# Will this change to a Trainium2 kernel pass its check?

The kernel runs 3 model parts in a row (sana, mpt1b, qwenmoe) on the 8 cores of one Trainium2 chip. It is written with Tile and Bass and kept as a source tree under src/, which a build step joins into one file. The check builds it, runs it in the instruction-level simulator with the race detector on, and compares the outputs with a reference. The source before the change passes.

## The change

~~~diff
--- a/src/common/softmax.py
+++ b/src/common/softmax.py
@@ -1,10 +1,14 @@
 from src.common.base import ACTF, ALU, AXIS, F32, P
-def rows(kn, out, scores):
-    nc = kn.nc
-    top, total = kn.tile("m_max", [P, 1], F32), kn.tile("m_sum", [P, 1], F32)
-    nc.vector.reduce_max(out=top[:], in_=scores, axis=AXIS)
-    nc.vector.tensor_scalar(out=top[:], in0=top[:], scalar1=-1.0, scalar2=None, op0=ALU.mult)
-    nc.scalar.activation(out=out, in_=scores, func=ACTF.Exp, bias=top[:], accum_out=total[:])
-    nc.vector.reciprocal(out=total[:], in_=total[:])
-    nc.vector.tensor_scalar(out=out, in0=out, scalar1=total[:], scalar2=None, op0=ALU.mult)
+def rows(kn, pairs):
+    nc, stats = kn.nc, []
+    for _, scores in pairs:
+        top, total = kn.tile("m_max", [P, 1], F32), kn.tile("m_sum", [P, 1], F32)
+        nc.vector.reduce_max(out=top[:], in_=scores, axis=AXIS)
+        nc.vector.tensor_scalar(out=top[:], in0=top[:], scalar1=-1.0, scalar2=None, op0=ALU.mult)
+        stats.append((top, total))
+    for (out, scores), (top, total) in zip(pairs, stats):
+        nc.scalar.activation(out=out, in_=scores, func=ACTF.Exp, bias=top[:], accum_out=total[:])
+    for (out, _), (_, total) in zip(pairs, stats):
+        nc.vector.reciprocal(out=total[:], in_=total[:])
+        nc.vector.tensor_scalar(out=out, in0=out, scalar1=total[:], scalar2=None, op0=ALU.mult)
 
--- a/src/common/stream.py
+++ b/src/common/stream.py
@@ -30,13 +30,15 @@
     def hold(self, *event):
         hold(self.kn, self.nc.sync, self.kn[("event", *event)], "loads keep clear of the exchange")
 class Weights:
-    def __init__(self, kn, name, cuts, columns):
-        self.cuts, self.tiles = list(zip(cuts, cuts[1:])), []
+    def __init__(self, kn, name, cuts, columns, many=1):
+        self.cuts, self.tiles, self.many = list(zip(cuts, cuts[1:])), [], many
         for i, (a, b) in enumerate(self.cuts):
-            self.tiles.append(kn.arena.tile(name, [P, b - a, columns], BF16, part=i, at=a * columns * 2))
+            shape = [P, many, b - a, columns] if many > 1 else [P, b - a, columns]
+            self.tiles.append(kn.arena.tile(name, shape, BF16, part=i, at=a * columns * 2 * many))
         kn.kept[name] = self
     def __getitem__(self, k):
-        return next(t[:, k - a, :] for (a, b), t in zip(self.cuts, self.tiles) if a <= k < b)
+        t, a = next((t, a) for (a, b), t in zip(self.cuts, self.tiles) if a <= k < b)
+        return t[:, :, k - a, :] if self.many > 1 else t[:, k - a, :]
     def pieces(self, loads):
         return [(t, list(loads(a, b, t))) for (a, b), t in zip(self.cuts, self.tiles)]
 def piece(tile, *loads):
--- a/src/mpt1b/attend.py
+++ b/src/mpt1b/attend.py
@@ -15,27 +15,29 @@
 def slope_rows(kn):
     row = kn.keep("slope_row", [ROWS, HEADS, P], BF16)
     kn.nc.vector.tensor_copy(out=row[:], in_=kn["slope"][:].unsqueeze(2).to_broadcast([ROWS, HEADS, P]))
-def scores(kn, s, h):
-    nc, n = kn.nc, (s + 1) * P
-    sc = kn.psum("aux", [P, n], F32)
-    nc.tensor.matmul(sc[:], lhsT=kn["m_qt", s][:, h, :], rhs=kn["m_kt"][:, h, 0:n], start=True, stop=False)
-    nc.tensor.matmul(sc[:], lhsT=kn["slope_row"][:, h, :], rhs=kn["place"][:].rearrange("p a b -> p (a b)")[:, 0:n], start=False, stop=False)
-    nc.tensor.matmul(sc[:, n - P : n], lhsT=kn.const.ident[:], rhs=kn.const.causal[:], start=False, stop=True)
-    p = kn.tile("m_p", [P, n], BF16)
-    softmax.rows(kn, p[:], sc[:])
-    return p
-def values(kn, s, h, p, out):
-    ps = transpose.blocks(kn, p, s + 1)
-    pt = kn.tile("m_pt", [P, s + 1, P], BF16)
-    kn.evac.copy(pt[:], ps[:], ("act", "dve")[h])
-    for r in range(s + 1):
-        v = kn["m_v"][:, r, h * P : (h + 1) * P]
-        kn.nc.tensor.matmul(out, lhsT=v, rhs=pt[:, r, :], start=r == 0, stop=r == s)
-def send_mix(kn, s, ps):
-    acc = kn.psum("acc", [P, HEADS, P], F32)
+def scores(kn, s):
+    nc, n, pairs = kn.nc, (s + 1) * P, []
+    for h in range(HEADS):
+        sc = kn.psum("aux", [P, n], F32)
+        nc.tensor.matmul(sc[:], lhsT=kn["m_qt", s][:, h, :], rhs=kn["m_kt"][:, h, 0:n], start=True, stop=False)
+        nc.tensor.matmul(sc[:], lhsT=kn["slope_row"][:, h, :], rhs=kn["place"][:].rearrange("p a b -> p (a b)")[:, 0:n], start=False, stop=False)
+        nc.tensor.matmul(sc[:, n - P : n], lhsT=kn.const.ident[:], rhs=kn.const.causal[:], start=False, stop=True)
+        pairs.append((kn.tile("m_p", [P, n], BF16)[:], sc[:]))
+    softmax.rows(kn, pairs)
+    return [p for p, _ in pairs]
+def turn(kn, s, ps):
+    out = []
     for h, p in enumerate(ps):
-        values(kn, s, h, p, acc[:, h, :])
-    mix = kn.tile("m_cols", [P, HEADS, P], BF16)
+        turned, pt = transpose.blocks(kn, p, s + 1), kn.tile("m_pt", [P, s + 1, P], BF16)
+        kn.evac.copy(pt[:], turned[:], ("act", "dve")[h])
+        out.append(pt)
+    return out
+def send_mix(kn, s, pts):
+    acc, mix = kn.psum("acc", [P, HEADS, P], F32), kn.tile("m_cols", [P, HEADS, P], BF16)
+    for h, pt in enumerate(pts):
+        for r in range(s + 1):
+            v = kn["m_v"][:, r, h * P : (h + 1) * P]
+            kn.nc.tensor.matmul(acc[:, h, :], lhsT=v, rhs=pt[:, r, :], start=r == 0, stop=r == s)
     kn.evac.copy(mix[:], acc[:], "act")
     send(kn, ("m_mix", s), kn["g0"][:, s], mix)
 
--- a/src/mpt1b/loads.py
+++ b/src/mpt1b/loads.py
@@ -4,12 +4,14 @@
 from src.mpt1b.config import COLS, D, KT, UP
 def flat(run):
     return run.rearrange("p k n -> p (k n)")
-def spread(kn, layer, name, cuts):
-    w = kn.ins[f"{layer}_w_{name}"][:, :].rearrange("(p k) n -> p k n", k=KT)
-    return Weights(kn, f"{layer}_{name}", cuts, COLS).pieces(lambda a, b, t: [(flat(t[:]), flat(w[:, a:b, :]))])
-def qkv(kn, layer="mpt1b", step=2):
-    cuts = range(0, KT + 1, step)
-    return [piece for pieces in zip(*(spread(kn, layer, n, cuts) for n in "qkv")) for piece in pieces]
+def spread(kn, name, sources, cuts):
+    ws, many = [kn.ins[s][:, :].rearrange("(p k) n -> p k n", k=KT) for s in sources], len(sources)
+    def loads(a, b, t):
+        return [(flat(t[:, i] if many > 1 else t[:]), flat(w[:, a:b, :])) for i, w in enumerate(ws)]
+    return Weights(kn, name, cuts, COLS, many).pieces(loads)
+def qkv(kn, cuts=(0, 8, KT)):
+    pieces = spread(kn, "mpt1b_qk", ["mpt1b_w_q", "mpt1b_w_k"], cuts), spread(kn, "mpt1b_v", ["mpt1b_w_v"], cuts)
+    return [piece for both in zip(*pieces) for piece in both]
 def output(kn):
     src = k_major(kn.ins["mpt1b_w_o"][:, :])
     return Weights(kn, "mpt1b_o", (0, 8, KT), COLS).pieces(lambda a, b, t: [(t[:], src[:, a:b, :])])
--- a/src/mpt1b/norms.py
+++ b/src/mpt1b/norms.py
@@ -21,8 +21,10 @@
     return scaled(kn, "x3", s, kn["x3"][:, s, 0:COLS], 0)
 def send_first(kn, s, h):
     send_scaled(kn, "h1", s, h)
-def send_second(kn, s):
-    send_scaled(kn, "m_h2", s, scaled(kn, "m_x2", s, kn["m_x2", s][:], 1))
+def second(kn, s):
+    return scaled(kn, "m_x2", s, kn["m_x2", s][:], 1)
+def send_second(kn, s, h):
+    send_scaled(kn, "m_h2", s, h)
 def moments(kn, key, s):
     return late_mean.moments(kn, "late_mv", key, s, EPS, shift(kn, key, s))
 
--- a/src/mpt1b/oproj.py
+++ b/src/mpt1b/oproj.py
@@ -11,5 +11,6 @@
     kn.kept["event", "m_o", s] = accumulate(kn, [kn["g0"][:, s, k, :] for k in range(KT)], [(acc[:], [w[k] for k in range(KT)])])
     x2 = kn["m_x2", s][:]
     kn.nc.vector.tensor_tensor(out=x2, in0=kn["x3"][:, s, 0:COLS], in1=acc[:], op=ALU.add)
-    norm.send_stats(kn, ("m_x2", s), x2)
+def send_stats(kn, s):
+    norm.send_stats(kn, ("m_x2", s), kn["m_x2", s][:])
 
--- a/src/mpt1b/plan.py
+++ b/src/mpt1b/plan.py
@@ -1,12 +1,12 @@
 ROWS = 16 * 256 * 2
 PLACES = {
-    "mpt1b_q": ("r3", 0, 1), "mpt1b_k": ("r3", ROWS, 1), "mpt1b_v": ("r3", 2 * ROWS, 1), "mpt1b_o": ("r4", 0, 1),
+    "mpt1b_qk": ("r3", 0, 1), "mpt1b_v": ("r3", 2 * ROWS, 1), "mpt1b_o": ("r4", 0, 1),
     "mpt_up": ("r1", 0, 1), "mpt_down0": ("x", 0, 1), "mpt_down1": ("r2", 0, 1),
     "m_qk": ("b", 0, 2), "m_v": ("b", 2048, 1), "m_kt": ("b", 3584, 1), "m_qt": ("b", 5120, 3), "m_p": ("b", 6656, 4), "m_pt": ("b", 9728, 2),
     "m_hid": ("b", 0, 2), "m_hid_t": ("b", 4096, 2), "m_part": ("r4", 0, 2),
     "m_x2": ("c", 0, 1), "y1": ("b", 9728, 3), "m_rows": ("kt", 4096, 2), "m_cols": ("kt", 0, 7),
     "slope": ("con", 1952, 1), "slope_row": ("con", 1984, 1), "place": ("con", 2496, 1),
     "m_max": ("con", 3264, 4), "m_sum": ("con", 3392, 4), "m_rstd": ("d", 576, 10), "late_mv": ("con", 3520, 6), "m_g_a_col": ("con", 3840, 1), "m_g_m_col": ("con", 3872, 1), "m_up_g": ("a", 0, 1),
-    "qkv_g": ("a", 1024, 1), "m_free": ("a", 4096, 2), "gains": ("d", 1152, 1),
+    "qkv_g": ("a", 1024, 1), "m_free": ("a", 4096, 2), "m_rq": ("con", 1568, 3), "gains": ("d", 1152, 1),
 }
 
--- a/src/mpt1b/qkv.py
+++ b/src/mpt1b/qkv.py
@@ -6,27 +6,34 @@
 def prepare(kn):
     kn.keep("m_v", [P, SLOTS, COLS], BF16)
     kn.keep("m_kt", [P, HEADS, SLOTS * P], BF16)
-def begin(kn, s):
-    accs = [kn.psum("acc", [P, COLS], F32) for _ in range(3)]
-    kn.kept["event", "m_begin", s] = multiply(kn, s, accs, range(KT // 2))
+def begin(kn, s, between=lambda: None):
+    accs = kn.psum("acc", [P, 2, COLS], F32), kn.psum("acc", [P, COLS], F32)
+    multiply(kn, s, accs, range(KT // 4))
+    between()
+    kn.kept["event", "m_begin", s] = multiply(kn, s, accs, range(KT // 4, KT // 2))
     return accs
 def multiply(kn, s, accs, ks):
-    weights = [[kn[f"mpt1b_{n}"][k] for k in ks] for n in "qkv"]
-    outs = [(a[:], w) for a, w in zip(accs, weights)]
+    outs = [(a[:], [kn[n][k] for k in ks]) for a, n in zip(accs, ("mpt1b_qk", "mpt1b_v"))]
     return accumulate(kn, [kn["g1"][:, s, k, :] for k in ks], outs, first=ks[0] == 0, last=ks[-1] == KT - 1)
+def moments(kn, s):
+    kn.kept["moments", s] = mean, r = norms.moments(kn, "x3", s)
+    rq = kn.keep("m_rq", [P, 1], F32, slot=s)
+    kn.nc.vector.tensor_scalar(out=rq[:], in0=r, scalar1=SCALE, scalar2=None, op0=ALU.mult)
 def finish(kn, s, accs):
     kn.kept["event", "m_qkv", s] = multiply(kn, s, accs, range(KT // 2, KT))
-    mean, r = norms.moments(kn, "x3", s)
-    qk, rq = kn.tile("m_qk", [P, 2 * COLS], BF16), kn.tile("rstd", [P, 1], F32)
-    kn.nc.vector.tensor_scalar(out=rq[:], in0=r, scalar1=SCALE, scalar2=None, op0=ALU.mult)
-    outs = (qk[:, 0:COLS], rq[:]), (qk[:, COLS:], r), (kn["m_v"][:, s, :], r)
-    for i, (out, by) in enumerate(outs):
-        t = kn.tile("m_free", [P, COLS], F32)
-        late_mean.without_mean(kn, t[:], accs[i][:], mean, kn["qkv_g"][:, i, :])
-        kn.evac.scale(out, t[:], by, "act")
+    mean, r = kn["moments", s]
+    g, qk, v = kn["qkv_g"], kn.tile("m_qk", [P, 2 * COLS], BF16), kn["m_v"][:, s, :]
+    for acc, sums, outs in ((accs[0], g[:, 0:2, :], ((qk[:, 0:COLS], kn["m_rq", s][:]), (qk[:, COLS:], r))), (accs[1], g[:, 2:3, :], ((v, r),))):
+        t = kn.tile("m_free", [P, 2 * COLS], F32)
+        n = len(outs) * COLS
+        flat = acc[:].rearrange("p a b -> p (a b)") if len(outs) > 1 else acc[:]
+        late_mean.without_mean(kn, t[:, 0:n], flat, mean, sums.rearrange("p a b -> p (a b)"))
+        for i, (out, by) in enumerate(outs):
+            kn.evac.scale(out, t[:, i * COLS : (i + 1) * COLS], by, "act")
     return qk
 def sums(kn, n):
-    return late_mean.sums(kn, kn["m_g_a_col"], [P] * KT, [kn[f"mpt1b_{n}"][k] for k in range(KT)])
+    weights = [kn["mpt1b_v"][k] if n == "v" else kn["mpt1b_qk"][k][:, "qk".index(n), :] for k in range(KT)]
+    return late_mean.sums(kn, kn["m_g_a_col"], [P] * KT, weights)
 def spread_sums(kn, n, columns):
     out = kn.kept.get("qkv_g") or kn.keep("qkv_g", [P, 3, COLS], F32)
     late_mean.spread(kn, out[:, "qkv".index(n), :], columns, 0, "act")
--- a/src/qwenmoe/attend.py
+++ b/src/qwenmoe/attend.py
@@ -1,5 +1,5 @@
 from src.common.base import ACTF, ALU, AXIS, BF16, F32, P
-from src.qwenmoe import keys, scratch
+from src.qwenmoe import keys, loads, scratch
 from src.qwenmoe.config import HEADS, PAIRS, PAST, SCALE, SEQS
 from src.qwenmoe.qkv import split
 NEW = PAST
@@ -39,11 +39,11 @@
     dve.tensor_copy(out=pt, in_=ps[:])
     v = scratch.view(kn, "qkv")[:, 2 * HEADS :, :].rearrange("e h b -> e (h b)")
     dve.tensor_tensor(out=fresh, in0=v, in1=new[:], op=ALU.mult)
-    acc, cache = kn.psum("acc", [P, PAIRS], F32), kn["values"]
+    acc = kn.psum("acc", [P, PAIRS], F32)
     for h in range(HEADS):
         for b in range(SEQS):
             at = slice(h * SEQS + b, h * SEQS + b + 1)
             for j in range(2):
-                pe.matmul(acc[:, at], lhsT=cache[:, b * HEADS + h, j, :], rhs=pt[:, j, at], start=j == 0, stop=j == 1)
+                pe.matmul(acc[:, at], lhsT=loads.value(kn, b, h, j), rhs=pt[:, j, at], start=j == 0, stop=j == 1)
     dve.tensor_tensor(out=scratch.view(kn, "mix").rearrange("e h b -> e (h b)"), in0=fresh, in1=acc[:], op=ALU.add)
 
--- a/src/qwenmoe/loads.py
+++ b/src/qwenmoe/loads.py
@@ -3,16 +3,20 @@
 from src.common.stream import Weights
 from src.mpt1b import loads as mpt_loads
 from src.qwenmoe.config import D, E, HEADS, PAIRS
-def qkv(kn):
-    return mpt_loads.qkv(kn, "qwenmoe", 4)
+def qkv(kn, cuts=(0, 4, 8, 12, 16)):
+    made = [mpt_loads.spread(kn, f"qwenmoe_{n}", [f"qwenmoe_w_{n}"], cuts) for n in "qkv"]
+    return [piece for pieces in zip(*made) for piece in pieces]
 def output(kn):
     src = k_major(kn.ins["qwenmoe_w_o"][:, :])
     return Weights(kn, "q_wo", (0, 1, 2), D).pieces(lambda a, b, t: [(t[:], src[:, a:b, :])])
-def values(kn, step=4):
-    t = kn.keep("values", [P, PAIRS, 2, E], BF16)
-    view = t[:].rearrange("p (b h) j e -> p b h j e", h=HEADS)
+def values(kn, i, step=4):
+    n = PAIRS // HEADS // 2
+    t = kn.kept["values", i] = kn.arena.tile("values", [P, n, HEADS, 2, E], BF16, part=i, at=i * n * HEADS * 2 * E * 2)
     src = kn.ins["qwenmoe_v_past"][:, :, :, :].rearrange("b h (p j) e -> p b h j e", j=2)
-    return [(t, [(view[:, b : b + step], src[:, b : b + step]) for b in range(0, PAIRS // HEADS, step)])]
+    return t, [(t[:, b : b + step], src[:, n * i + b : n * i + b + step]) for b in range(0, n, step)]
+def value(kn, b, h, j):
+    n = PAIRS // HEADS // 2
+    return kn["values", b // n][:, b % n, h, j, :]
 def small(kn):
     raw, half = kn.keep("q_vec_rows", [8, P], BF16), E // 2
     out = [(raw[2 * i : 2 * i + 2, :], kn.ins[f"qwenmoe_b_{n}"][:].rearrange("(h e) -> h e", e=E)) for i, n in enumerate("qkv")]
--- a/src/schedule.py
+++ b/src/schedule.py
@@ -65,10 +65,10 @@
         mixes[s - 1] = mix.mix(kn, s - 1, qkv.turn_queries(kn, qs[s - 1]))
     mix.send_mix(kn, 2, mix.turn_mix(kn, mixes[2]))
     mixes[3] = mix.mix(kn, 3, qkv.turn_queries(kn, qs[3]))
-    weights = mpt_loads.qkv(kn, step=8)
-    kn.stream.load(weights[:3])
+    weights = mpt_loads.qkv(kn)
+    kn.stream.load(weights[:2])
     kn.stream.hold("q", 3)
-    kn.stream.load(weights[3:])
+    kn.stream.load(weights[2:])
     h = None
     for s in range(3):
         oproj.project_out(kn, s)
@@ -104,49 +104,62 @@
 def mpt1b(kn, last):
     mpt_qkv.prepare(kn)
     mpt_oproj.prepare(kn)
-    accs, ps = {0: mpt_qkv.begin(kn, 0)}, {}
+    qk, ps, pts = {}, {}, {}
+    def turn_qk(s):
+        mpt_qkv.turn_qk(kn, s, qk[s])
+    accs = mpt_qkv.begin(kn, 0)
     kn.stream.hold("m_begin", 0)
     early, late = mpt_loads.down(kn)
     kn.stream.load(mpt_loads.output(kn) + mpt_loads.up(kn) + early[:2], limit=4096)
-    qk = {0: mpt_qkv.finish(kn, 0, accs[0])}
+    mpt_qkv.moments(kn, 0)
+    qk[0] = mpt_qkv.finish(kn, 0, accs)
     attend.slope_rows(kn)
-    accs[1] = mpt_qkv.begin(kn, 1)
-    def attend_to(s):
-        mpt_qkv.turn_qk(kn, s, qk[s])
-        ps[s] = [attend.scores(kn, s, h) for h in range(2)]
-    attend_to(0)
-    qk[1] = mpt_qkv.finish(kn, 1, accs[1])
-    accs[2] = mpt_qkv.begin(kn, 2)
-    attend.send_mix(kn, 0, ps[0])
-    attend_to(1)
-    qk[2] = mpt_qkv.finish(kn, 2, accs[2])
-    attend.send_mix(kn, 1, ps[1])
+    mpt_qkv.moments(kn, 1)
+    accs = mpt_qkv.begin(kn, 1, lambda: turn_qk(0))
+    ps[0] = attend.scores(kn, 0)
+    qk[1] = mpt_qkv.finish(kn, 1, accs)
+    mpt_qkv.moments(kn, 2)
+    pts[0] = attend.turn(kn, 0, ps[0])
+    accs = mpt_qkv.begin(kn, 2, lambda: turn_qk(1))
+    attend.send_mix(kn, 0, pts[0])
+    ps[1] = attend.scores(kn, 1)
+    qk[2] = mpt_qkv.finish(kn, 2, accs)
+    pts[1] = attend.turn(kn, 1, ps[1])
+    turn_qk(2)
+    attend.send_mix(kn, 1, pts[1])
     mix.send_mix(kn, 3, last)
-    attend_to(2)
+    ps[2] = attend.scores(kn, 2)
     mpt_oproj.project(kn, 0)
-    attend.send_mix(kn, 2, ps[2])
-    norms.send_second(kn, 0)
+    h = norms.second(kn, 0)
+    mpt_oproj.send_stats(kn, 0)
+    pts[2] = attend.turn(kn, 2, ps[2])
+    norms.send_second(kn, 0, h)
+    attend.send_mix(kn, 2, pts[2])
     mpt_oproj.project(kn, 1)
+    h = norms.second(kn, 1)
+    mpt_oproj.send_stats(kn, 1)
     oproj.project_out(kn, 3)
+    normal = up.scaled(kn, 3)
+    oproj.send_stats(kn, 3)
+    norms.send_second(kn, 1, h)
     columns = mpt_mlp.sums(kn, 0)
-    norms.send_second(kn, 1)
+    up.send_normal(kn, 3, normal)
     mpt_mlp.spread_sums(kn, 0, columns)
     columns = mpt_mlp.sums(kn, 1)
-    up.send_normal(kn, 3, up.scaled(kn, 3))
-    oproj.send_stats(kn, 3)
     mpt_mlp.spread_sums(kn, 1, columns)
     hs = {0: mpt_mlp.up(kn, 0)}
     mpt_oproj.project(kn, 2)
+    h = norms.second(kn, 2)
+    mpt_oproj.send_stats(kn, 2)
     hidden = up.up(kn, 3)
-    norms.send_second(kn, 2)
-    hs[1] = mpt_mlp.up(kn, 1)
+    norms.send_second(kn, 2, h)
+    hs[1] = mpt_mlp.up(kn, 1, lambda: mpt_mlp.turn_hidden(kn, 0, hs[0]))
     up.send_hidden(kn, 3, hidden)
     kn.stream.hold("m_up", 0)
     kn.stream.load(early[2:] + late, limit=4096)
     kn.stream.load((keys.load(kn, i) for i in range(3)), limit=2048)
     kn.stream.load(q_loads.small(kn))
     kn.stream.load(q_loads.qkv(kn), limit=2048)
-    mpt_mlp.turn_hidden(kn, 0, hs[0])
     mpt_mlp.down(kn, 0)
     mpt_mlp.turn_hidden(kn, 1, hs[1])
     kn.ex.settle(1)
@@ -157,26 +170,32 @@
     down.send_rows(kn, (1, 2))
     q_qkv.prepare(kn)
     down.down(kn, 3)
-    kn.stream.load(q_loads.values(kn))
+    kn.stream.load([q_loads.values(kn, 0)], limit=2048)
 def last(kn):
-    hidden = mpt_mlp.up(kn, 2, lambda: out.reduce(kn, 0))
-    q_norm.send_normal(kn, q_norm.normal(kn))
+    normal = []
+    def begin():
+        out.reduce(kn, 0)
+        normal.append(q_norm.normal(kn))
+    hidden = mpt_mlp.up(kn, 2, begin)
+    q_norm.send_normal(kn, *normal)
     down.send_rows(kn, (3,))
     out.send_rows(kn, (0,))
     for i in range(3, 6):
         keys.turn(kn, i)
     kn.stream.load((keys.load(kn, i) for i in range(6, 8)), limit=2048)
-    mpt_mlp.turn_hidden(kn, 2, hidden)
-    mpt_mlp.down(kn, 2, 0)
-    products = q_qkv.project(kn)
+    kn.stream.hold("arrived", "q_h", 0)
+    kn.stream.load([q_loads.values(kn, 1)], limit=2048)
     kn.stream.load(q_loads.output(kn), limit=4096)
     for s in range(4):
         down.store(kn, s)
+    mpt_mlp.turn_hidden(kn, 2, hidden)
+    out.reduce(kn, 1)
+    mpt_mlp.down(kn, 2, 0)
+    products = q_qkv.project(kn)
     q_qkv.scale(kn, *products)
     for i in range(6, keys.CHUNKS):
         keys.turn(kn, i, "act")
     q_qkv.rotate(kn)
-    out.reduce(kn, 1)
     q_attend.columns(kn)
     scores = q_attend.rows(kn)
     out.send_rows(kn, (1,))
~~~

## Review

The change regroups the weights, the softmax and the order of src/schedule.py. The question: what do lines 81 to 160 of src/schedule.py do before the change, and in which order are its steps called?

~~~text
$ cat -n src/schedule.py | sed -n '81,160p'
81	    columns = up.sums(kn)
82	    up.send_normal(kn, 2, h)
83	    up.spread_sums(kn, columns)
84	    for s in range(3):
85	        hidden = up.up(kn, s)
86	        if s:
87	            up.send_hidden(kn, s - 1, h)
88	        h = hidden
89	    columns = {"q": mpt_qkv.sums(kn, "q")}
90	    up.send_hidden(kn, 2, h)
91	    columns["k"] = mpt_qkv.sums(kn, "k")
92	    for s in range(3):
93	        down.down(kn, s)
94	        if s:
95	            norms.send_first(kn, s - 1, h)
96	        h = norms.first(kn, s)
97	        down.send_stats(kn, s)
98	    columns["v"] = mpt_qkv.sums(kn, "v")
99	    norms.send_first(kn, 2, h)
100	    down.send_rows(kn, (0,))
101	    for n, c in columns.items():
102	        mpt_qkv.spread_sums(kn, n, c)
103	    return last
104	def mpt1b(kn, last):
105	    mpt_qkv.prepare(kn)
106	    mpt_oproj.prepare(kn)
107	    accs, ps = {0: mpt_qkv.begin(kn, 0)}, {}
108	    kn.stream.hold("m_begin", 0)
109	    early, late = mpt_loads.down(kn)
110	    kn.stream.load(mpt_loads.output(kn) + mpt_loads.up(kn) + early[:2], limit=4096)
111	    qk = {0: mpt_qkv.finish(kn, 0, accs[0])}
112	    attend.slope_rows(kn)
113	    accs[1] = mpt_qkv.begin(kn, 1)
114	    def attend_to(s):
115	        mpt_qkv.turn_qk(kn, s, qk[s])
116	        ps[s] = [attend.scores(kn, s, h) for h in range(2)]
117	    attend_to(0)
118	    qk[1] = mpt_qkv.finish(kn, 1, accs[1])
119	    accs[2] = mpt_qkv.begin(kn, 2)
120	    attend.send_mix(kn, 0, ps[0])
121	    attend_to(1)
122	    qk[2] = mpt_qkv.finish(kn, 2, accs[2])
123	    attend.send_mix(kn, 1, ps[1])
124	    mix.send_mix(kn, 3, last)
125	    attend_to(2)
126	    mpt_oproj.project(kn, 0)
127	    attend.send_mix(kn, 2, ps[2])
128	    norms.send_second(kn, 0)
129	    mpt_oproj.project(kn, 1)
130	    oproj.project_out(kn, 3)
131	    columns = mpt_mlp.sums(kn, 0)
132	    norms.send_second(kn, 1)
133	    mpt_mlp.spread_sums(kn, 0, columns)
134	    columns = mpt_mlp.sums(kn, 1)
135	    up.send_normal(kn, 3, up.scaled(kn, 3))
136	    oproj.send_stats(kn, 3)
137	    mpt_mlp.spread_sums(kn, 1, columns)
138	    hs = {0: mpt_mlp.up(kn, 0)}
139	    mpt_oproj.project(kn, 2)
140	    hidden = up.up(kn, 3)
141	    norms.send_second(kn, 2)
142	    hs[1] = mpt_mlp.up(kn, 1)
143	    up.send_hidden(kn, 3, hidden)
144	    kn.stream.hold("m_up", 0)
145	    kn.stream.load(early[2:] + late, limit=4096)
146	    kn.stream.load((keys.load(kn, i) for i in range(3)), limit=2048)
147	    kn.stream.load(q_loads.small(kn))
148	    kn.stream.load(q_loads.qkv(kn), limit=2048)
149	    mpt_mlp.turn_hidden(kn, 0, hs[0])
150	    mpt_mlp.down(kn, 0)
151	    mpt_mlp.turn_hidden(kn, 1, hs[1])
152	    kn.ex.settle(1)
153	    for i in range(3):
154	        keys.turn(kn, i)
155	    kn.stream.load((keys.load(kn, i) for i in range(3, 6)), limit=2048)
156	    mpt_mlp.down(kn, 1)
157	    down.send_rows(kn, (1, 2))
158	    q_qkv.prepare(kn)
159	    down.down(kn, 3)
160	    kn.stream.load(q_loads.values(kn))
~~~

Hazards to settle: PSUM banks for accs of [P, 2, COLS], bytes of m_rq at con 1568, m_free doubled at a 4096, values split into parts, and exchange order with a new hold on ("arrived", "q_h", 0). The question: which files define psum, tile, hold and the arena?

~~~text
$ grep -rnE '^ *(def|class) ' src/common
src/common/transpose.py:2:def blocks(kn, src, n, rows=P, ways=1):
src/common/norm.py:2:def send_stats(kn, key, x, rows=slice(0, P)):
src/common/norm.py:9:def moments(kn, stats, n=P):
src/common/norm.py:13:def rstd(kn, out, var, eps):
src/common/norm.py:16:def root(kn, out, x):
src/common/norm.py:18:def gathered(kn, key, n=P):
src/common/norm.py:20:def gathered_into(kn, out, key):
src/common/rank0.py:6:def engines(chip):
src/common/rank0.py:8:def send(kn, parts, buffers):
src/common/base.py:10:def width(shape, dtype):
src/common/arena.py:4:class Arena:
src/common/arena.py:5:    def __init__(self, tc, stack, regions, places, banks):
src/common/arena.py:12:    def tile(self, name, shape, dtype, part=None, at=0):
src/common/arena.py:19:    def psum(self, tag, shape, dtype):
src/common/split.py:5:def main_cols(pid):
src/common/split.py:7:def tail_cols(pid):
src/common/split.py:9:def own(rank, n):
src/common/split.py:12:def k_major(w):
src/common/stream.py:5:def cut(src, limit):
src/common/stream.py:8:class Stream:
src/common/stream.py:9:    def __init__(self, kn):
src/common/stream.py:12:    def load(self, pieces, queue=None, limit=LONG, depth=RING):
src/common/stream.py:26:    def small(self, pieces):
src/common/stream.py:30:    def hold(self, *event):
src/common/stream.py:32:class Weights:
src/common/stream.py:33:    def __init__(self, kn, name, cuts, columns):
src/common/stream.py:38:    def __getitem__(self, k):
src/common/stream.py:40:    def pieces(self, loads):
src/common/stream.py:42:def piece(tile, *loads):
src/common/order.py:3:def hold(kn, engine, event, reason):
src/common/order.py:5:def free(kn, later, earlier, reason):
src/common/evac.py:3:class Evac:
src/common/evac.py:4:    def __init__(self, nc):
src/common/evac.py:6:    def pick(self, n, engine=None):
src/common/evac.py:11:    def copy(self, out, in_, engine=None):
src/common/evac.py:15:    def relu(self, out, in_, engine=None):
src/common/evac.py:19:    def scale(self, out, in_, by, engine=None):
src/common/evac.py:23:    def affine(self, out, in_, by, plus, engine=None):
src/common/rows.py:4:def spread(dst, src, partitions=P):
src/common/rows.py:6:class OwnRows:
(81 lines in all)
~~~

The list names src/common/arena.py as the home of tile and psum. The question: how does the arena place a tile, a part and a PSUM tag?

~~~text
$ cat -n src/common/arena.py | sed -n '1,60p'
1	import concourse.bass as bass
2	from src.common.base import width
3	BANK = 2048
4	class Arena:
5	    def __init__(self, tc, stack, regions, places, banks):
6	        self.start, at = {}, 0
7	        for name, size in regions.items():
8	            self.start[name], at = (at, size), at + size
9	        self.places, self.banks = places, banks
10	        self.sbuf = stack.enter_context(tc.sbuf_pool(name="arena", bufs=1))
11	        self.bank = stack.enter_context(tc.tile_pool(name="banks", bufs=1, space=bass.MemoryType.PSUM))
12	    def tile(self, name, shape, dtype, part=None, at=0):
13	        region, offset, bufs = self.places[name]
14	        start, size = self.start[region]
15	        slot = -(-width(shape, dtype) // 32) * 32
16	        assert offset + at + bufs * slot <= size, f"{name}: {offset + at} + {bufs} x {slot} bytes in {region} of {size}"
17	        tag = name if part is None else f"{name}_{part}"
18	        return self.sbuf.tile(shape, dtype, name=tag, tag=tag, bufs=bufs, offset=start + offset + at)
19	    def psum(self, tag, shape, dtype):
20	        first, bufs = self.banks[tag]
21	        assert width(shape, dtype) <= BANK, f"{tag}: {shape} is more than a bank"
22	        return self.bank.tile(shape, dtype, name=tag, tag=tag, bufs=bufs, offset=first * BANK)
~~~

The arena gives each name a fixed region offset, with regions, places and banks passed in; lines 13 to 18 of src/common/arena.py place a part at offset plus at, with the assertion on size. The question: where are the places, regions and banks written for the whole of src/?

~~~text
$ grep -rnE 'PLACES|REGIONS|BANKS|Arena\(|^    "[a-z]|"x": |"con"' src
src/mpt1b/plan.py:2:PLACES = {
src/mpt1b/plan.py:3:    "mpt1b_q": ("r3", 0, 1), "mpt1b_k": ("r3", ROWS, 1), "mpt1b_v": ("r3", 2 * ROWS, 1), "mpt1b_o": ("r4", 0, 1),
src/mpt1b/plan.py:4:    "mpt_up": ("r1", 0, 1), "mpt_down0": ("x", 0, 1), "mpt_down1": ("r2", 0, 1),
src/mpt1b/plan.py:5:    "m_qk": ("b", 0, 2), "m_v": ("b", 2048, 1), "m_kt": ("b", 3584, 1), "m_qt": ("b", 5120, 3), "m_p": ("b", 6656, 4), "m_pt": ("b", 9728, 2),
src/mpt1b/plan.py:6:    "m_hid": ("b", 0, 2), "m_hid_t": ("b", 4096, 2), "m_part": ("r4", 0, 2),
src/mpt1b/plan.py:7:    "m_x2": ("c", 0, 1), "y1": ("b", 9728, 3), "m_rows": ("kt", 4096, 2), "m_cols": ("kt", 0, 7),
src/mpt1b/plan.py:8:    "slope": ("con", 1952, 1), "slope_row": ("con", 1984, 1), "place": ("con", 2496, 1),
src/mpt1b/plan.py:9:    "m_max": ("con", 3264, 4), "m_sum": ("con", 3392, 4), "m_rstd": ("d", 576, 10), "late_mv": ("con", 3520, 6), "m_g_a_col": ("con", 3840, 1), "m_g_m_col": ("con", 3872, 1), "m_up_g": ("a", 0, 1),
src/mpt1b/plan.py:10:    "qkv_g": ("a", 1024, 1), "m_free": ("a", 4096, 2), "gains": ("d", 1152, 1),
src/main.py:19:        kn = Kernel(tc, ins, outs, Arena(tc, stack, memory.REGIONS, memory.PLACES, memory.BANKS))
src/qwenmoe/scratch.py:4:    "qkv": ("g1", 0, (128, 6, 16), F32), "split": ("g1", 384, (128, 2, 64), BF16), "direct": ("g1", 640, (128, 64), F32),
src/qwenmoe/scratch.py:5:    "turned": ("g1", 896, (128, 4, 16), F32), "q": ("g1", 1152, (128, 32), BF16), "product": ("g1", 1216, (128, 32), F32),
src/qwenmoe/scratch.py:6:    "product2": ("g1", 1344, (128, 2, 32), BF16), "scores2": ("g1", 1472, (128, 2, 2, 32), BF16), "pt": ("g1", 1728, (128, 2, 32), BF16),
src/qwenmoe/scratch.py:7:    "mix": ("g1", 1856, (128, 2, 16), BF16), "fresh": ("g1", 1920, (128, 32), F32), "small": ("g1", 2048, (32, 4), F32),
src/qwenmoe/scratch.py:8:    "scale2": ("g1", 2080, (16, 2), BF16), "part": ("g0", 0, (16, 2048), BF16), "rows": ("g1", 0, (16, 2048), BF16),
src/qwenmoe/plan.py:2:PLACES = {
src/qwenmoe/plan.py:3:    "qwenmoe_q": ("r3", 0, 1), "qwenmoe_k": ("r3", ROWS, 1), "qwenmoe_v": ("r3", 2 * ROWS, 1), "q_wo": ("r1", 0, 1),
src/qwenmoe/plan.py:4:    "key_t": ("kt", 0, 1), "k_raw": ("a", 2048, 3), "values": ("r2", 16384, 1), "q_ht": ("st", 2112, 1),
src/qwenmoe/plan.py:5:    "q_rows": ("c", 6720, 1), "q_cols": ("c", 7744, 1), "swap": ("d", 0, 1), "q_vec": ("d", 256, 1), "q_vec_rows": ("d", 288, 1), "q_p": ("con", 1984, 1), "sum_tmp": ("con", 768, 1),
src/sana/plan.py:3:PLACES = {
src/sana/plan.py:4:    "sana_wk": ("r1", 0, 1), "sana_wv": ("r1", QKV, 1), "sana_wq": ("r1", 2 * QKV, 1),
src/sana/plan.py:5:    "sana_wo": ("r2", 0, 1), "sana_wup": ("r2", W, 1), "sana_wdown": ("r2", 2 * W, 1),
src/sana/plan.py:6:    "sana_k": ("b", 0, 1), "sana_v": ("b", 2304, 1), "cols": ("kt", 8832, 7),
src/sana/plan.py:7:    "sana_qt": ("b", 5120, 2), "state": ("b", 6656, 1), "key_sum": ("b", 7424, 1), "den": ("b", 7456, 2), "scaled": ("kt", 7680, 1),
src/sana/plan.py:8:    "xn": ("r3", 0, 4), "res": ("c", 0, 1), "x3": ("c", 4480, 1),
src/sana/plan.py:9:    "rows0": ("c", 6720, 1), "rows1": ("c", 7488, 1), "rows2": ("c", 8256, 1), "rows3": ("c", 9024, 1), "rows4": ("c", 9792, 1),
src/sana/plan.py:10:    "mix3": ("a", 0, 1), "own_rows": ("a", 4096, 1), "keep_last": ("b", 8672, 1), "sana_g_m": ("d", 0, 1), "gb_m_col": ("con", 3712, 1),
src/sana/plan.py:11:    "ln1_mv": ("kt", 16000, 1), "ln1_sum": ("con", 1568, 3), "ln1_square": ("kt", 8832, 1), "sana_mv": ("kt", 16032, 4), "up_g": ("kt", 5120, 1), "up_b": ("kt", 6240, 1), "b_o": ("kt", 2240, 1),
src/memory.py:1:from src.mpt1b.plan import PLACES as MPT1B
src/memory.py:2:from src.qwenmoe.plan import PLACES as QWENMOE
src/memory.py:3:from src.sana.plan import PLACES as SANA
src/memory.py:4:REGIONS = {
src/memory.py:5:    "g0": 20480,
src/memory.py:6:    "g1": 20480,
src/memory.py:7:    "x": 17920,
src/memory.py:8:    "kt": 16384,
src/memory.py:9:    "st": 2624,
src/memory.py:10:    "r1": 32768,
src/memory.py:11:    "r2": 32768,
src/memory.py:12:    "r3": 24576,
(53 lines in all)
~~~

m_rq takes con 1568 with 3 slots, where sana's ln1_sum also lies. The grep cut the list at 40 of 53 lines. The question: what are the region sizes, the PSUM banks and the mapping in src/memory.py?

~~~text
$ cat -n src/memory.py | sed -n '1,60p'
1	from src.mpt1b.plan import PLACES as MPT1B
2	from src.qwenmoe.plan import PLACES as QWENMOE
3	from src.sana.plan import PLACES as SANA
4	REGIONS = {
5	    "g0": 20480,
6	    "g1": 20480,
7	    "x": 17920,
8	    "kt": 16384,
9	    "st": 2624,
10	    "r1": 32768,
11	    "r2": 32768,
12	    "r3": 24576,
13	    "r4": 8192,
14	    "con": 3904,
15	    "a": 8192,
16	    "b": 11264,
17	    "c": 10560,
18	    "d": 2688,
19	}
20	COMMON = {
21	    "g0": ("g0", 0, 1), "g1": ("g1", 0, 1), "x": ("x", 0, 1), "stats": ("st", 0, 1),
22	    "ident": ("con", 0, 1), "block": ("con", 256, 1), "causal": ("con", 512, 1),
23	    "vec_rows": ("con", 768, 1), "ln1_vec": ("con", 1024, 1), "ln_stats": ("con", 1184, 2),
24	    "sum16": ("con", 1440, 1), "odd16": ("con", 1472, 1), "ones": ("con", 1504, 1), "half": ("con", 1536, 1),
25	    "sum_cols": ("con", 1664, 3), "stat_out": ("d", 896, 8), "mean_var": ("con", 1760, 4), "rstd": ("con", 1888, 2),
26	}
27	PLACES = COMMON | SANA | MPT1B | QWENMOE
28	BANKS = {"acc": (0, 4), "tp": (4, 2), "aux": (6, 2)}
~~~

Banks give acc four, tp two and aux two; m_rq ends at 1568 + 3 x 32 = 1664, where sum_cols starts, and m_free ends at 4096 + 2 x 2048 = 8192 of region a if COLS is 256. The m_free tile starts at a 4096, as own_rows does and as m_free did before the change, and its doubled slots may meet k_raw in region a. A hazard opens in the hold on an event named arrived and in the moved sends. The question: where in src/ are events, arrivals, settle and semaphores set?

~~~text
$ grep -rnE '"event"|arrived|settle|hold\(|free\(|alloc_semaphore|softmax\.rows|def keep|def tile' src
src/mpt1b/mlp.py:23:            kn.kept["event", "m_up", s] = last
src/mpt1b/mlp.py:37:        kn.ex.settle(2)
src/mpt1b/mlp.py:49:    kn.ex.arrived(("part", s), [got])
src/mpt1b/attend.py:25:    softmax.rows(kn, p[:], sc[:])
src/mpt1b/qkv.py:11:    kn.kept["event", "m_begin", s] = multiply(kn, s, accs, range(KT // 2))
src/mpt1b/qkv.py:18:    kn.kept["event", "m_qkv", s] = multiply(kn, s, accs, range(KT // 2, KT))
src/mpt1b/oproj.py:11:    kn.kept["event", "m_o", s] = accumulate(kn, [kn["g0"][:, s, k, :] for k in range(KT)], [(acc[:], [w[k] for k in range(KT)])])
src/main.py:17:def tile_stack_sana_mpt1b_qwenmoe_kernel(tc, ins, outs):
src/qwenmoe/keys.py:21:        free(kn, copy, before[0], "each step writes columns of its own")
src/sana/project.py:6:    kn.kept["event", name, s] = accumulate(kn, [buf[0:n, s, k, :] for k, n in enumerate(rows)], [(acc[:], [w[k][0:n] for k, n in enumerate(rows)])])
src/sana/qkv.py:45:    kn.kept["event", "q", s] = accumulate(kn, operands(kn, s, ks), [(pq[:], weights(kn, "q", ks))])
src/schedule.py:70:    kn.stream.hold("q", 3)
src/schedule.py:108:    kn.stream.hold("m_begin", 0)
src/schedule.py:144:    kn.stream.hold("m_up", 0)
src/schedule.py:152:    kn.ex.settle(1)
src/schedule.py:197:        kn.ex.settle_direct()
src/schedule.py:198:        kn.ex.settle()
src/common/norm.py:8:    kn.ex.arrived(key, [dst])
src/common/rank0.py:10:    ex.settle_direct()
src/common/arena.py:12:    def tile(self, name, shape, dtype, part=None, at=0):
src/common/stream.py:11:        self.ring = [kn.tc.alloc_semaphore(f"stream{i}") for i in range(RING)]
src/common/stream.py:30:    def hold(self, *event):
src/common/stream.py:31:        hold(self.kn, self.nc.sync, self.kn[("event", *event)], "loads keep clear of the exchange")
src/common/order.py:3:def hold(kn, engine, event, reason):
src/common/order.py:5:def free(kn, later, earlier, reason):
src/common/columns.py:18:    kn.ex.arrived(key, done)
src/common/exchange.py:15:        self.settle(DEPTH - 1)
src/common/exchange.py:27:    def arrived(self, key, buffers):
src/common/exchange.py:29:        self.kept["event", "arrived", *key] = mark
src/common/exchange.py:30:    def settle_direct(self):
src/common/exchange.py:35:    def settle(self, leave=0):
src/common/pipeline.py:5:        self.full, self.act, self.dve = (kn.tc.alloc_semaphore(f"pipeline_{n}") for n in ("full", "act", "dve"))
src/common/kernel.py:11:    def keep(self, name, shape, dtype, slot=None):
~~~

The event arrived is set in src/common/exchange.py lines 27 to 29, and settle is called there at line 15 and in mlp.py line 37. The question: how deep is the exchange, and what do its settle and arrived wait for?

~~~text
$ cat -n src/common/exchange.py | sed -n '1,60p'
1	from collections import deque
2	from src.common.base import GROUPS
3	DEPTH = 6
4	TO_RANK0 = 7
5	class Exchange:
6	    def __init__(self, kn, stack, sets, shared):
7	        self.kept = kn.kept
8	        self.cc = stack.enter_context(kn.tc.collective(replica_groups=GROUPS, sems=DEPTH + 1 + TO_RANK0 + sets, shared_outs=shared))
9	        self.ring = deque(self.cc.sems[:DEPTH])
10	        self.direct = self.cc.sems[DEPTH]
11	        self.to_rank0, self.landing = list(self.cc.sems[DEPTH + 1 :][:TO_RANK0]), deque(self.cc.sems[DEPTH + 1 + TO_RANK0 :])
12	        self.sets, self.leaving, self.on_direct = {}, deque(), None
13	        self.sent = kn.nc.gpsimd.remote_dma_broadcast_local_sem_inc
14	    def open(self, key):
15	        self.settle(DEPTH - 1)
16	        one = self.sets[key] = {"landed": self.landing[0], "left": self.ring[0], "due": 0, "sources": []}
17	        self.ring.rotate(-1)
18	        self.landing.rotate(-1)
19	        self.leaving.append(one)
20	        return one
21	    def send(self, key, dst, src, pattern, sizes=None, spread="repeat"):
22	        one = self.sets.get(key) or self.open(key)
23	        one["due"] += self.cc.remote_dma_broadcast_einops(
24	            dst, src, remote_sem=one["landed"], local_sem=one["left"], sizes=sizes, **{spread: pattern}
25	        )
26	        one["sources"].append(src)
27	    def arrived(self, key, buffers):
28	        mark = self.cc.wait_inc(self.sets[key]["landed"], self.sets[key]["due"], acquire=buffers)
29	        self.kept["event", "arrived", *key] = mark
30	    def settle_direct(self):
31	        if self.on_direct:
32	            n, sources = self.on_direct
33	            self.cc.wait_inc(self.direct, n, acquire_for_writing=sources, block_collective=True)
34	            self.on_direct = None
35	    def settle(self, leave=0):
36	        while len(self.leaving) > leave:
37	            one = self.leaving.popleft()
38	            n = self.sent * len(one["sources"])
39	            self.cc.wait_inc(one["left"], n, acquire_for_writing=one["sources"], block_collective=True)
~~~

In exchange.py, open settles to 5 left and keys share landing semaphores in rotation. The earlier grep put settle(2) at src/mpt1b/mlp.py line 37 and the m_up event at line 23. The question: what do up, turn_hidden and down do in mlp.py, and what does up do with its between argument?

~~~text
$ cat -n src/mpt1b/mlp.py | sed -n '1,60p'
1	from functools import partial
2	from src.common import late_mean, transpose
3	from src.common.base import ACTF, BF16, F32, P
4	from src.common.matmul import accumulate
5	from src.mpt1b import norms
6	from src.mpt1b.config import COLS, D, KT, UP
7	from src.mpt1b.loads import down_tile
8	HALF = 512
9	def sums(kn, i):
10	    at = slice(i * HALF, (i + 1) * HALF)
11	    return late_mean.sums(kn, kn["m_g_m_col"], [P] * KT, [kn["mpt_up"][k][:, at] for k in range(KT)])
12	def spread_sums(kn, i, columns):
13	    out = kn["m_up_g"] if i else kn.keep("m_up_g", [P, UP], BF16)
14	    late_mean.spread(kn, out[:, i * HALF : (i + 1) * HALF], columns, 0, "act", parts=1)
15	def up(kn, s, between=lambda: None):
16	    halves = [kn.psum("acc", [P, HALF], F32) for _ in range(UP // HALF)]
17	    w, h, g = kn["mpt_up"], kn.tile("m_hid", [P, UP], BF16), kn["m_up_g"]
18	    lhs = [kn["g1"][:, s, k, :] for k in range(KT)]
19	    for i, acc in enumerate(halves):
20	        at = slice(i * HALF, (i + 1) * HALF)
21	        last = accumulate(kn, lhs, [(acc[:], [w[k][:, at] for k in range(KT)])])
22	        if i == 0:
23	            kn.kept["event", "m_up", s] = last
24	            mean, r = norms.moments(kn, "m_x2", s)
25	            between()
26	        late_mean.without_mean(kn, acc[:], acc[:], mean, g[:, at])
27	        kn.nc.scalar.activation(out=h[:, at], in_=acc[:], func=ACTF.Gelu_apprx_tanh, scale=r)
28	    return h
29	def turn_hidden(kn, s, h):
30	    ps = transpose.blocks(kn, h, UP // P)
31	    ht = kn.keep("m_hid_t", [P, UP // P, P], BF16, slot=s)
32	    for i, e in enumerate(("dve", "act")):
33	        kn.evac.copy(ht[:, 4 * i : 4 * i + 4, :], ps[:, 4 * i : 4 * i + 4, :], e)
34	def down(kn, s, half=None):
35	    ht, jobs, ks = kn["m_hid_t", s], [], range(UP // P)
36	    if s == 2 and not half:
37	        kn.ex.settle(2)
38	    part = kn["m_part", s] if half else kn.keep("m_part", [P, D], BF16, slot=s)
39	    cols = slice(0, D) if half is None else slice(half * D // 2, (half + 1) * D // 2)
40	    for c in range(cols.start, cols.stop, HALF):
41	        engine, at = ("dve", "act")[c // HALF % 2], slice(c, c + HALF)
42	        copy = partial(kn.evac.copy, part[:, at], engine=engine)
43	        jobs.append((kn.psum("acc", [P, HALF], F32), [ht[:, k, :] for k in ks], [down_tile(kn, k)[:, at] for k in ks], ((engine, lambda acc, copy=copy: copy(acc[:])),)))
44	    kn.pipeline.run(jobs, [ht, *kn["mpt_down0"].tiles, *kn["mpt_down1"].tiles], [part])
45	    if half == 0:
46	        return
47	    got = received(kn, s)
48	    kn.ex.send(("part", s), got, part[:].rearrange("p (r c) -> p r c", c=COLS), "R p S c -> S p R c", spread="rearrange")
49	    kn.ex.arrived(("part", s), [got])
50	def received(kn, s):
51	    return kn["g0"][:, s, 0:16, :].rearrange("p (r c) t -> p r (c t)", c=2)
~~~

m_part slot reuse depends on settle(2) at mlp.py line 37, so the order of sends decides it. The arrived mark comes from wait_inc of the collective. The question: which lines of lib/concourse define wait_inc and its acquire arguments?

~~~text
$ grep -rnE 'def (wait_inc|collective|remote_dma_broadcast_einops|manual_schedule|tile_critical|add_dep_helper)|block_collective|acquire_for_writing' lib/concourse
(library or docs, not printed)
~~~

In lib/concourse the grep points to tile.py, lines 727 to 806, for wait_inc. The question: what does tile.py make of an arrival mark?

~~~text
$ cat -n lib/concourse/tile.py | sed -n '727,806p'
(library or docs, not printed)
~~~

The exchange's arrived key ends in a mark stored under an event name. The question: what does hold in src/common/order.py add to the sync engine?

~~~text
$ cat -n src/common/order.py | sed -n '1,20p'
1	from concourse import mybir
2	WAIT = mybir.DependencyInfo(mybir.DependencyClass.Sync, mybir.DependencyReason.DATA)
3	def hold(kn, engine, event, reason):
4	    kn.tc.add_manual_dep(engine.nop().ins, event.ins.name, WAIT, reason=reason)
5	def free(kn, later, earlier, reason):
6	    kn.tc.declare_no_dep(later.ins, earlier.ins, reason=reason)
~~~

The order.py lines showed a sync nop with a manual dependency on the mark, and wait_inc in tile.py says that later accesses of the buffers in acquire= wait for the arrivals. q_norm.normal now runs inside up(2). The question: what do normal and send_normal in src/qwenmoe/norm.py read and allocate?

~~~text
$ cat -n src/qwenmoe/norm.py | sed -n '1,30p'
1	from src.common import norm, transpose
2	from src.common.base import ALU, BF16, F32, P
3	from src.common.columns import send
4	from src.qwenmoe.config import COLS, EPS, SEQS, TOKENS
5	ROWS = 32
6	def normal(kn):
7	    y, h = kn["y1", 0], kn.tile("q_rows", [P, COLS], BF16)
8	    norm.send_stats(kn, ("q_x", 0), y[:], TOKENS)
9	    kn.nc.vector.tensor_tensor(out=h[0:ROWS, :], in0=y[0:ROWS, :], in1=kn["gains"][0:ROWS, 2, :], op=ALU.mult)
10	    return h
11	def send_normal(kn, h):
12	    ps = transpose.blocks(kn, h[0:ROWS, :], 2, rows=ROWS, ways=2)
13	    out = kn.tile("q_cols", [P, 2, SEQS], BF16)
14	    kn.evac.copy(out[:], ps[:, :, TOKENS], "dve")
15	    send(kn, ("q_h", 0), kn["q_ht"], out, spread=16)
16	def scale(kn):
17	    mv = norm.gathered(kn, ("q_x", 0), SEQS)
18	    mean, var, r = mv[0:SEQS, 0:1], mv[0:SEQS, 1:2], kn.tile("rstd", [P, 1], F32)
19	    kn.nc.vector.scalar_tensor_tensor(out=r[0:SEQS], in0=mean, scalar=mean, in1=var, op0=ALU.mult, op1=ALU.add)
20	    norm.rstd(kn, r[0:SEQS], r[0:SEQS], EPS)
21	    return r[0:SEQS]
~~~

normal in src/qwenmoe/norm.py sends q_x and returns q_rows. Banks and bytes fit on the lines read. Still open is whether a manual dependency on an arrival mark lowers cleanly. The question: does the changed kernel pass the check?

## Verdict

1. The change merges the q and k weights, splits values in two, pairs the softmax and moves sends, moments and loads.
2. PSUM: [P, 2, 256] F32 is 2 x 256 x 4 = 2048 bytes, the limit in arena.py line 21. Two acc tiles plus one in send_mix fit four banks; two scores fit two aux banks.
3. SBUF: m_rq ends at 1568 + 3 x 32 = 1664, where sum_cols starts; m_free ends at 4096 + 2 x 2048 = 8192, the size of region a. Its second slot may meet own_rows and k_raw; the k_raw loads are traced after finish(2). The release of own_rows was not opened and is likely ordered by Tile.
4. Exchange: mlp.py line 37 leaves two sets. Before, as now, part 0, part 1, q_x and q_h are opened ahead of down(2, 0), so the source of m_part 0 is waited out. settle(1) still leaves part 0. m_h2 still derives from project, which reads m_mix.
5. Lifetimes: m_p has four slots and m_pt two; pts are read by send_mix before the next turn, so no slot wait should close a cycle.
6. Heaviest risk: the sync hold on the q_h mark. order.py adds a dependency on a mark that executes nothing; tile.py says that later accesses of the acquired buffers wait for the arrivals. q_h is sent ahead of it and what is queued behind feeds no q_h. The lowering was not read, so this stays open, likely harmless.

Forecast: passes.

## The check

~~~text
tile_stack_sana_mpt1b_qwenmoe.py: 52 modules, 1558 lines
Relative error of output 0 in the simulator: 2.700e-03
Relative error of output 1 in the simulator: 4.003e-03
Relative error of output 2 in the simulator: 4.813e-03
1 passed
~~~

## What the pass rests on

The check passed, with relative errors of 2.700e-03, 4.003e-03 and 4.813e-03, so the hold on the mark lowered cleanly. The changed turn keeps the turned tiles of both heads until send_mix reads them, so the two m_pt slots of src/mpt1b/plan.py line 5 now carry that order. The question: does the kernel still build with one m_pt slot?

The two slots of m_pt let turn in src/mpt1b/attend.py allocate the tile of head 1 while the tile of head 0 still waits for its reader, the matmuls in send_mix, which src/schedule.py traces later. The old values read each tile before the next was allocated, so one slot would likely have served there. With one slot the tile of head 1 waits for the release of head 0, and that release stands behind it in the manual order, so Tile's scheduler should find a deadlock at the build.

~~~diff
--- a/src/mpt1b/plan.py
+++ b/src/mpt1b/plan.py
@@ -2,7 +2,7 @@
 PLACES = {
     "mpt1b_qk": ("r3", 0, 1), "mpt1b_v": ("r3", 2 * ROWS, 1), "mpt1b_o": ("r4", 0, 1),
     "mpt_up": ("r1", 0, 1), "mpt_down0": ("x", 0, 1), "mpt_down1": ("r2", 0, 1),
-    "m_qk": ("b", 0, 2), "m_v": ("b", 2048, 1), "m_kt": ("b", 3584, 1), "m_qt": ("b", 5120, 3), "m_p": ("b", 6656, 4), "m_pt": ("b", 9728, 2),
+    "m_qk": ("b", 0, 2), "m_v": ("b", 2048, 1), "m_kt": ("b", 3584, 1), "m_qt": ("b", 5120, 3), "m_p": ("b", 6656, 4), "m_pt": ("b", 9728, 1),
     "m_hid": ("b", 0, 2), "m_hid_t": ("b", 4096, 2), "m_part": ("r4", 0, 2),
     "m_x2": ("c", 0, 1), "y1": ("b", 9728, 3), "m_rows": ("kt", 4096, 2), "m_cols": ("kt", 0, 7),
     "slope": ("con", 1952, 1), "slope_row": ("con", 1984, 1), "place": ("con", 2496, 1),
~~~

Deadlock at the build is likely: Tile's scheduler should report a wait for the slot of m_pt, held by the tile of head 0 in the first turn, whose reading matmuls in send_mix come later in the order.

~~~text
tile_stack_sana_mpt1b_qwenmoe.py: 52 modules, 1558 lines
Relative error of output 0 in the simulator: 2.700e-03
Relative error of output 1 in the simulator: 4.003e-03
Relative error of output 2 in the simulator: 4.813e-03
1 passed
~~~

The kernel built and passed with the same errors, so the forecast of a deadlock was wrong and one m_pt slot suffices for this check. The question: where does lib/concourse/tile_rust.pyi describe manual_schedule and sbuf_pool?

~~~text
$ grep -rnE 'def (manual_schedule|sbuf_pool|tile|tile_pool|declare_no_dep)\b|manual_schedule|write block|in program order|overlap' lib/concourse/tile_rust.pyi
(library or docs, not printed)
~~~

The grep in tile_rust.pyi pointed to tile methods at lines 111 and 220, to the pools at lines 789 and 799 and to manual_schedule at line 667, without their text. The question: what do the pages in docs say of sbuf_pool and of its slots?

~~~text
$ grep -rnE 'sbuf_pool|SbufPool|without (a )?slots?|bump' docs
(library or docs, not printed)
~~~

The question: how does the tile of an SBUF pool treat bufs and a given offset?

~~~text
$ cat -n lib/concourse/tile_rust.pyi | sed -n '200,275p'
(library or docs, not printed)
~~~

The docs and tile_rust.pyi did not show how sbuf_pool treats slots. One m_pt slot likely passed because the copy of head 1 may wait while the tensor engine goes on to send_mix for head 0, so no cycle forms. The question: does the split of values rest on separate bytes for its two halves?

The part and at arguments of the values tile in src/qwenmoe/loads.py give each half its own tag and 8192 bytes of r2. Without them both halves share one slot. The load of half 1 then waits until the last matmul on half 0, at h = 1 and b = 7, has read it. In src/qwenmoe/attend.py that matmul stands on the tensor engine behind the one at h = 0 and b = 8, which needs half 1. Each waits for the other, so Tile's scheduler should refuse the order as a deadlock at the build.

~~~diff
--- a/src/qwenmoe/loads.py
+++ b/src/qwenmoe/loads.py
@@ -11,7 +11,7 @@
     return Weights(kn, "q_wo", (0, 1, 2), D).pieces(lambda a, b, t: [(t[:], src[:, a:b, :])])
 def values(kn, i, step=4):
     n = PAIRS // HEADS // 2
-    t = kn.kept["values", i] = kn.arena.tile("values", [P, n, HEADS, 2, E], BF16, part=i, at=i * n * HEADS * 2 * E * 2)
+    t = kn.kept["values", i] = kn.arena.tile("values", [P, n, HEADS, 2, E], BF16)
     src = kn.ins["qwenmoe_v_past"][:, :, :, :].rearrange("b h (p j) e -> p b h j e", j=2)
     return t, [(t[:, b : b + step], src[:, n * i + b : n * i + b + step]) for b in range(0, n, step)]
 def value(kn, b, h, j):
~~~

Deadlock at the build is likely: Tile's scheduler should find the load of values half 1 waiting for the slot of half 0, whose last reading matmul stands behind a matmul that needs half 1.

~~~text
tile_stack_sana_mpt1b_qwenmoe.py: 52 modules, 1558 lines
E   concourse.bass_interp.DeadlockException: Deadlock detected!
E   Tile values_5971 (needed by I-7032, InstRemoteWaitInc from src/common/stream.py:20) is waiting for a slot of tag 'values' (without tag= or offset=, a tile's tag is its name) of pool 'arena' (bufs=1); all of that tag's slots are held by values_5309.
E   If the tiles on a line above must be live at the same time, raise bufs= for their tag or give some of them another tag.
E   If tiles on the same bytes must be live at the same time, give one of them other bytes, for example with offset= or a larger ring window.
Core 0 deadlocked waiting for tile slot values_5971 (space=SB, bytes=1048576, tag=Some("values_arena_95")) in I-7032
(cores stuck: [0]; every core's waits and its program are in check.log)
1 failed
~~~

## Why

The check passed; no single run isolates all that this rests on. One condition is borne out: in src/qwenmoe/loads.py, part=i and at= give each half of values its own tag and bytes. With both removed, the build deadlocked on the single slot of tag values, held by the earlier tile. Whether the alternating reads or the place of the load in the order closed the cycle is not isolated.

The forecast of a deadlock with one m_pt slot slipped in taking a later release for a cycle. Head 1's copy is on dve, and in send_mix head 0's matmuls precede head 1's, so the copy could likely wait.

In these runs one slot held for m_pt, whose head 0 is read wholly before head 1, and failed for the values halves, whose reads alternate, while separate slots held for both.

Read before the verdict: src/schedule.py:81-160, src/common/arena.py:1-60, src/memory.py:1-60, src/common/exchange.py:1-60, src/mpt1b/mlp.py:1-60, lib/concourse/tile.py:727-806, src/common/order.py:1-20, src/qwenmoe/norm.py:1-30.
